# Will this change to a Trainium2 kernel pass its check?

The kernel runs 3 model parts in a row (llama1b, internvit, internlm) on the 8 cores of one Trainium2 chip. It is written with Tile and Bass and kept as a source tree under src/, which a build step joins into one file. The check builds it, runs it in the instruction-level simulator with the race detector on, and compares the outputs with a reference. The source before the change passes.

## The change

~~~diff
--- a/src/common/stream.py
+++ b/src/common/stream.py
@@ -24,6 +24,13 @@
                 for sem, (dst, src) in zip(sems, now):
                     engine.dma_start(out=dst, in_=src).then_inc(sem, 16)
         self.kit.weave.set(loaded.landed, costs.AFTER[DMA])
+    def small(self, loaded, parts, engine):
+        sem = self.kit.tc.alloc_semaphore(f"small{self.n}")
+        yield DMA, 0.1
+        with self.kit.tc.tile_critical(name=f"small{self.n}", done={(sem, 16 * len(parts)): [loaded.tile[:]]}):
+            for dst, src in parts:
+                engine.dma_start(out=dst, in_=src).then_inc(sem, 16)
+        self.kit.weave.set(loaded.landed, 2.0 + 0.4 * len(parts))
 def size_of(ap):
     n = 2
     for s in ap.shape:
--- a/src/common/vectors.py
+++ b/src/common/vectors.py
@@ -15,7 +15,7 @@
         self.parts.append((self.flat[at : at + rows, :], ap.rearrange("(r c) -> r c", c=P)))
     def load(self, engine):
         parts, self.parts = self.parts, []
-        yield from self.kit.stream.load(self.flat, parts, engine)
+        yield from self.kit.stream.small(self.flat, parts, engine)
     def add_own(self, name, vector):
         for m in range(2):
             self.add(f"{name}{m}", vector[self.kit.own(m)])
~~~

## Review

The diff replaces Stream.load by a new Stream.small in the vectors' load, with one semaphore for all parts. What does the existing Stream.load in src/common/stream.py do with semaphores and the critical section that small leaves out?

~~~text
$ cat -n src/common/stream.py | sed -n '1,60p'
1	from src.common import costs
2	from src.common.costs import DMA
3	from src.common.weave import Event
4	class Loaded:
5	    def __init__(self, tile):
6	        self.tile, self.landed = tile, Event()
7	    def __getitem__(self, key):
8	        return self.tile[key]
9	class Stream:
10	    def __init__(self, kit, ring):
11	        self.kit, self.n = kit, 0
12	        self.all = [kit.tc.alloc_semaphore(f"weights{i}") for i in range(ring)]
13	        self.sems = self.all
14	    def limit(self, n):
15	        self.sems = self.all[:n]
16	    def load(self, loaded, parts, engine=None):
17	        engine = engine or self.kit.nc.sync
18	        yield DMA, sum(size_of(src) for _, src in parts) / costs.LOAD_RATE[len(self.sems)]
19	        for i in range(0, len(parts), len(self.sems)):
20	            now = parts[i : i + len(self.sems)]
21	            sems = [self.sems[(self.n + k) % len(self.sems)] for k in range(len(now))]
22	            self.n += len(now)
23	            with self.kit.tc.tile_critical(name=f"load{self.n}", done={(sem, 16): [loaded.tile[:]] for sem in sems}):
24	                for sem, (dst, src) in zip(sems, now):
25	                    engine.dma_start(out=dst, in_=src).then_inc(sem, 16)
26	        self.kit.weave.set(loaded.landed, costs.AFTER[DMA])
27	def size_of(ap):
28	    n = 2
29	    for s in ap.shape:
30	        n *= s
31	    return n
32	def rows(ap):
33	    return ap.rearrange("(b p) c -> p b c", p=128)
34	def blocks(tile, src, n=1):
35	    return [(tile[:, b : b + n, :], src[:, b : b + n, :]) for b in range(0, src.shape[1], n)]
36	def pieces(tile, src, n, columns=256):
37	    return [(tile[:, b : b + n, c : c + columns], src[:, b : b + n, c : c + columns]) for c in range(0, src.shape[2], columns) for b in range(0, src.shape[1], n)]
38	class Columns:
39	    def __init__(self, kit, prefix, src):
40	        self.kit, self.prefix, self.src = kit, prefix, rows(src)
41	        self.n = self.src.shape[2] // 4
42	        self.tiles, self.landed = {}, [Event() for _ in range(4)]
43	    def load(self, q):
44	        t = Loaded(self.kit.tile(f"{self.prefix}{q}", [128, self.src.shape[1], self.n]))
45	        self.tiles[q], t.landed = t, self.landed[q]
46	        yield from self.kit.stream.load(t, blocks(t, self.src[:, :, self.n * q : self.n * (q + 1)], 4))
47	    def __getitem__(self, key):
48	        p, b, c = key
49	        q, at = divmod(c.start, self.n)
50	        return self.tiles[q][p, b, at : at + c.stop - c.start]
51	class Quarters:
52	    def __init__(self, kit, prefix, src, count):
53	        self.kit, self.prefix, self.src, self.n = kit, prefix, rows(src), count // 4
54	        self.tiles, self.landed = {}, {q: Event() for q in range(4)}
55	    def load(self, q):
56	        t = Loaded(self.kit.tile(f"{self.prefix}{q}", [128, self.n, self.src.shape[2]]))
57	        self.tiles[q], t.landed = t, self.landed[q]
58	        yield from self.kit.stream.load(t, pieces(t, self.src[:, self.n * q : self.n * (q + 1), :], self.n))
59	    def __getitem__(self, key):
60	        p, b, c = key
~~~

Stream.load takes ring semaphores, at most one DMA and 16 per semaphore in a critical section, and advances self.n; small leaves self.n alone and puts every part on one fresh semaphore with target 16 times the parts. How many parts does the vectors' load pass, and who writes or reads flat besides it?

~~~text
$ cat -n src/common/vectors.py | sed -n '1,60p'
1	from src.common.kit import BF16, F32, P
2	from src.common.sections import END, START, V
3	from src.common.stream import Loaded
4	ROWS = 64
5	BUFFERS = {"vec_rows": (256, START, V, 1), "vec_cols": (4 * ROWS, START, END, 1), "vec_cols16": (2 * ROWS, START, END, 1)}
6	class Vectors:
7	    def __init__(self, kit):
8	        self.kit, self.used, self.done, self.where, self.parts = kit, 0, 0, {}, []
9	        self.flat = Loaded(kit.tile("vec_rows", [ROWS, P]))
10	        self.cols, self.cols16 = kit.tile("vec_cols", [P, ROWS], F32), kit.tile("vec_cols16", [P, ROWS])
11	    def add(self, name, ap, rows=1):
12	        at = self.used
13	        self.where[name] = at
14	        self.used += rows
15	        self.parts.append((self.flat[at : at + rows, :], ap.rearrange("(r c) -> r c", c=P)))
16	    def load(self, engine):
17	        parts, self.parts = self.parts, []
18	        yield from self.kit.stream.load(self.flat, parts, engine)
19	    def add_own(self, name, vector):
20	        for m in range(2):
21	            self.add(f"{name}{m}", vector[self.kit.own(m)])
22	        self.where[name] = self.where[name + "0"]
23	    def finish(self):
24	        kit, n = self.kit, self.used
25	        yield self.flat.landed
26	        bank = yield from kit.bank((P, P), BF16)
27	        yield "PE", 0.1
28	        kit.nc.tensor.transpose(bank[:, :n], self.flat[:n, :], kit.consts.ident[:n, :n])
29	        yield "DVE", 0.3
30	        for t in (self.cols, self.cols16):
31	            kit.nc.vector.tensor_copy(t[:, self.done : n], bank[:, self.done : n])
32	        bank.give()
33	        self.done = n
34	    def column(self, name, row=0):
35	        at = self.where[name] + row
36	        return self.cols[:, at : at + 1]
37	    def column16(self, name, row=0):
38	        at = self.where[name] + row
39	        return self.cols16[:, at : at + 1]
40	    def spread(self, out, name, row=0):
41	        at, n = self.where[name] + row, self.done
42	        self.kit.nc.tensor.matmul(out, lhsT=self.kit.consts.ident[:n, at : at + 1].broadcast_to([n, P]), rhs=self.flat[:n, :], start=True, stop=True)
~~~

flat is the tile vec_rows; finish transposes rows 0 to used, and done and used suggest load can run more than once into the one tile. Where are the vectors loaded, added, finished and spread, and on which engine?

~~~text
$ grep -rnE 'vectors|Vectors|add_own|\.spread\(|vecs?\b|\.small\(' src
src/internvit/config.py:22:def add_vectors(vec, ins):
src/internvit/config.py:24:        vec.add("vit_" + v, ins[f"internvit_{v}"][:], FB if v == "b_up" else 1)
src/internvit/config.py:26:        vec.add("vit_" + v, ins[f"internvit_{v}"][:], KB)
src/internvit/mlp.py:27:    nc, vec, cols, n, spread = kit.nc, kit.vec, cfg.SPANS[span], cfg.width(span), Event()
src/internvit/mlp.py:32:    kit.weave.add(f"v spread {span}", kit.weave.then(stats.spread(), spread), (1, span))
src/internvit/mlp.py:46:    nc.vector.tensor_scalar(t[:], bank[:, :n], vec.column("vit_b_down"), vec.column("vit_ls_m"), OP.add, OP.mult)
src/internvit/fold.py:12:            lhsT = self.kit.vec.column16("vit_" + vector, b).broadcast_to([P, P])
src/internvit/fold.py:15:        kit, vec, n = self.kit, self.kit.vec, self.across
src/internvit/fold.py:25:            vec.spread(bank[:, f * P : f * P + P], "vit_" + self.own[f][0], self.own[f][1])
src/internvit/fold.py:30:        kit, nc, vec, w, n = self.kit, self.kit.nc, self.kit.vec, self.w, self.columns
src/internvit/fold.py:45:                rhs = vec.column16("vit_" + self.bias, b)
src/internvit/fold.py:50:                nc.vector.tensor_add(self.plus[:, f : f + 1], bank[:, f : f + 1], vec.column("vit_" + name, row))
src/internvit/fold.py:54:            nc.vector.scalar_tensor_tensor(w[:, b, :], in0=w[:, b, :], scalar=vec.column("vit_" + self.gain, b), in1=less[:], op0=OP.mult, op1=OP.add)
src/internvit/run.py:26:    yield s.vectors_made
src/internvit/out_proj.py:8:    nc, vec, cols, n = kit.nc, kit.vec, cfg.SPANS[span], cfg.width(span)
src/internvit/out_proj.py:16:    nc.vector.tensor_scalar(t[:], bank[:, :n], vec.column("vit_b_o"), vec.column("vit_ls_a"), OP.add, OP.mult)
src/schedule.py:1:from src.common import consts, vectors
src/schedule.py:15:    buffers = merge(consts.BUFFERS, vectors.BUFFERS, plan.BUFFERS, vit_plan.BUFFERS, lm_plan.BUFFERS)
src/internlm/mlp.py:24:    kit.nc.vector.tensor_scalar(out, x.out[:, b % 8, :], kit.vec.column("lm_g_m", b), None, OP.mult)
src/common/vectors.py:6:class Vectors:
src/common/vectors.py:19:    def add_own(self, name, vector):
src/llama1b/mlp.py:20:    kit.weave.add(f"spread {g}", kit.weave.then(stats.spread(), ready), EVACUATE)
src/llama1b/run.py:1:from src.common import consts, vectors
src/llama1b/run.py:16:        self.q_folded, self.kv_folded, self.tables_made, self.vectors_made, self.own_made = (Event() for _ in range(5))
src/llama1b/run.py:33:    kit.vec = vectors.Vectors(kit)
src/llama1b/run.py:34:    kit.vec.add("lm_g_m", kit.ins["internlm_g_m"][:], 16)
src/llama1b/run.py:35:    vit.add_vectors(kit.vec, kit.ins)
src/llama1b/run.py:36:    first.append((None, kit.vec.load(nc.scalar)))
src/llama1b/run.py:65:    kit.vec.add_own("llama_g_m", ins["llama1b_g_m"])
src/llama1b/run.py:66:    yield from kit.vec.load(kit.nc.sync)
src/llama1b/run.py:86:    yield from kit.vec.finish()
src/llama1b/run.py:144:    weave.set(s.vectors_made)
src/llama1b/out_proj.py:16:    kit.nc.scalar.activation(h[:, m, :], s.x_mid[m][:, cols], ACT.Copy, scale=kit.vec.column("llama_g_m", m))
~~~

Two loads of vec_rows appear: src/llama1b/run.py line 36 on scalar and line 66 on sync; one finish at line 86. What order does src/llama1b/run.py give these two loads and finish?

~~~text
$ cat -n src/llama1b/run.py | sed -n '10,89p'
10	G = range(config.GROUPS)
11	class State:
12	    def __init__(self):
13	        self.turned, self.projected, self.hidden_done, self.out_done = ([Event() for _ in G] for _ in range(4))
14	        self.kv_ready, self.q_ready = [Event() for _ in G], [[Event() for _ in range(2)] for _ in G]
15	        self.y_ready = [[Event() for _ in G] for _ in range(2)]
16	        self.q_folded, self.kv_folded, self.tables_made, self.vectors_made, self.own_made = (Event() for _ in range(5))
17	        self.opened_m, self.y1_made, self.sent_last, self.quiet, self.entered_lm = (Event() for _ in range(5))
18	        self.down_free, self.hid_free = [Event() for _ in range(2)], [Event() for _ in G]
19	        self.gate_up_free = [Event() for _ in range(4)]
20	        self.mixed = [Event() for _ in G]
21	        self.down = []
22	        self.hid, self.stats = [{} for _ in G], [None for _ in G]
23	def start(kit):
24	    nc, s, weave = kit.nc, State(), kit.weave
25	    both = (nc.sync, nc.scalar)
26	    gain = kit.tile("l_g_a", [P, config.KB])
27	    nc.scalar.dma_start(out=gain[:], in_=kit.ins["llama1b_g_a"][:].rearrange("(p b) -> p b", b=config.KB))
28	    first = [enter.x_tile(kit, b, both[b]) for b in range(2)]
29	    first += [weights.projection(kit, n, 64, both[i]) for i, n in enumerate("kv")]
30	    first.append(weights.projection(kit, "q", config.QW))
31	    first += [rope.raw_table(kit, n) for n in ("cos", "sin")]
32	    first += [enter.x_tile(kit, b) for b in range(2, config.TB)]
33	    kit.vec = vectors.Vectors(kit)
34	    kit.vec.add("lm_g_m", kit.ins["internlm_g_m"][:], 16)
35	    vit.add_vectors(kit.vec, kit.ins)
36	    first.append((None, kit.vec.load(nc.scalar)))
37	    x0, x1, wk, wv, s.wq, cos, sin, *more = (loaded for loaded, _ in first)
38	    s.x = [x0, x1, *more[:-1]]
39	    for _, load in first:
40	        for _, cost in load:
41	            weave.advance("DMA", cost)
42	    weave.now = 0.0
43	    nc.scalar.preload_act_table_set("exp_and_others")
44	    kit.consts = consts.Consts(kit)
45	    s.qkv = qkv.prepare(kit)
46	    weave.engines.update({"ACT": 3.0, DVE: 2.5, POOL: 5.0, PE: 1.0})
47	    s.wkv, s.tabs = kit.tile("l_wkv", [P, config.KB, P]), [kit.tile("l_tab", [P, config.T]) for _ in range(2)]
48	    weave.add("fold kv", weave.then(weights.fold_kv(kit, gain, wk, wv, s.wkv), s.kv_folded), (3, 0, 1, 0))
49	    weave.add("fold q", weave.then(weights.fold_q(kit, gain, s.wq), s.q_folded), (3, 0, 1, 1))
50	    weave.add("tables", tables(kit, s, (cos, sin)), (3, 0, 1, 2))
51	    for g in G:
52	        weave.add(f"group {g}", qkv.group(kit, s, g), (3, g))
53	    s.x_mid = [kit.tile(f"l_x_mid{m}", [P, config.T], F32) for m in range(2)]
54	    return s
55	def tables(kit, s, raws):
56	    yield from kit.weave.all((3, 0, 1, 2), [("table", rope.turn_table(kit, n, sign, t)) for n, sign, t in zip(raws, (1.0, -1.0), s.tabs)])
57	    kit.weave.set(s.tables_made)
58	def loads(kit, s):
59	    ins, stream = kit.ins, kit.stream
60	    s.gu = {n: Columns(kit, "l_" + n, ins["llama1b_w_" + n][:, :]) for n in ("gate", "up")}
61	    yield from s.gu["gate"].load(0)
62	    kit.rank = kit.nc.sync.partition_id()
63	    yield DMA, 4.0
64	    nat = enter.load_own(kit)
65	    kit.vec.add_own("llama_g_m", ins["llama1b_g_m"])
66	    yield from kit.vec.load(kit.nc.sync)
67	    s.wo, load = weights.output(kit)
68	    yield from load
69	    stream.limit(4)
70	    s.x_own = kit.tile("l_x_own", [P, 2, config.T])
71	    kit.weave.add("x own", own(kit, s, nat), (3, 0, 9))
72	    for name, q in (("up", 0), ("gate", 1), ("gate", 2), ("gate", 3)):
73	        yield from s.gu[name].load(q)
74	    for g in G:
75	        yield s.turned[g]
76	        yield from s.gu["up"].load(g + 1)
77	    for g in G:
78	        yield s.projected[g]
79	    for half in range(2):
80	        loaded, load = weights.down(kit, half)
81	        s.down.append(loaded)
82	        yield from load
83	def own(kit, s, nat):
84	    yield s.turned[1]
85	    yield from enter.turn_own(kit, nat, s.x_own)
86	    yield from kit.vec.finish()
87	def hidden(kit, s, g, h):
88	    if g:
89	        yield s.projected[2] if g == 1 else s.opened_m
~~~

Where do the docs speak of tile_critical and of done?

~~~text
$ grep -rnE 'tile_critical|alloc_semaphore|done=' docs
(library or docs, not printed)
~~~

run.py lines 33 to 41 trace the first vectors load on scalar, 65 and 66 the second on sync; finish is in own, added at 71 after it. The docs search pointed to 02-tile.md lines 118 to 173. What do sections with done demand of counts, shared semaphores and listed tiles?

~~~text
$ cat -n docs/trainium-docs/programming-models/02-tile.md | sed -n '116,178p'
(library or docs, not printed)
~~~

The page says that values in done= count from where the section is entered, and that an increment of a listed semaphore waits for the count of the previous section, unless it comes from another core. Does src/schedule.py trace in a fixed order?

~~~text
$ cat -n src/schedule.py | sed -n '1,80p'
1	from src.common import consts, vectors
2	from src.common.arena import Arena, merge
3	from src.common.exchange import Epochs
4	from src.common.output import Rows
5	from src.common.stream import Stream
6	from src.common.weave import Weave
7	from src.internlm import plan as lm_plan
8	from src.internlm import run as lm_run
9	from src.internvit import config as vit
10	from src.internvit import plan as vit_plan
11	from src.internvit import run as vit_run
12	from src.llama1b import plan
13	from src.llama1b import run as llama_run
14	def run(kit):
15	    buffers = merge(consts.BUFFERS, vectors.BUFFERS, plan.BUFFERS, vit_plan.BUFFERS, lm_plan.BUFFERS)
16	    fixed = {**plan.FIXED, **lm_plan.FIXED}
17	    with kit.tc.tile_pool(name="arena", bufs=1) as pool, kit.tc.psum_pool(name="banks", bufs=1) as psum:
18	        kit.weave = Weave()
19	        kit.arena = Arena(kit.weave, pool, psum, buffers, fixed)
20	        with kit.tc.manual_schedule():
21	            stages(kit)
22	def stages(kit):
23	    kit.epochs = Epochs(kit, 52)
24	    kit.stream = Stream(kit, 12)
25	    s = llama_run.start(kit)
26	    s.rows = [
27	        Rows(kit, "l_out_", kit.outs[0], {(g, half): (256 * g, 2, half) for g in range(3) for half in range(2)}, s.entered_lm),
28	        Rows(kit, "v_out_", kit.outs[1], {i: (c.start, (c.stop - c.start) // 128, 0) for i, c in enumerate(vit.SPANS)}, s.entered_lm),
29	    ]
30	    kit.weave.add("loads", llama_run.loads(kit, s), (0,))
31	    kit.weave.add("llama", llama_run.controller(kit, s), (0,))
32	    kit.weave.add("vit", vit_run.controller(kit, s), (0,))
33	    kit.weave.add("lm", lm_run.controller(kit, s), (0,))
34	    kit.weave.run()
~~~

The first load's part count depends on add_vectors in src/internvit/config.py, named by the listing of the vectors' uses. How many vectors does it add, and do the rows fit in the 64 of vec_rows?

~~~text
$ cat -n src/internvit/config.py | sed -n '1,40p'
1	from src.common.kit import CORES
2	T = 640
3	D = 1024
4	KB = D // 128
5	HEADS = 2
6	FF = 4096 // CORES
7	FB = FF // 128
8	EPS = 1e-6
9	SCALE = 0.125
10	TB = T // 128
11	SPANS = (slice(0, 128), slice(128, 384), slice(384, 640))
12	WIDEST = 256
13	C8 = ("core_a", "core_b", "hbm")
14	OWN = ("b_q", "b_k", "b_v", "b_o", "ls_a", "b_up", "b_down", "ls_m")
15	WHOLE = ("g_a", "b_a", "g_m", "b_m")
16	def spec():
17	    out = {f"internvit_{v}": (C8,) for v in OWN}
18	    for w in ("w_q", "w_k", "w_v", "w_o", "w_up"):
19	        out[f"internvit_{w}"] = (None, C8)
20	    out["internvit_w_down"] = (C8, None)
21	    return out
22	def add_vectors(vec, ins):
23	    for v in OWN:
24	        vec.add("vit_" + v, ins[f"internvit_{v}"][:], FB if v == "b_up" else 1)
25	    for v in WHOLE:
26	        vec.add("vit_" + v, ins[f"internvit_{v}"][:], KB)
27	def width(span):
28	    return SPANS[span].stop - SPANS[span].start
~~~

The first load has 1 + 8 + 4 = 13 parts, 16 + 11 + 32 = 59 rows, so small's target is 16 times 13 = 208; the second has 2 parts. Open: other tenants of vec_rows bytes, ids, rotation of the ring. How does src/common/arena.py place and hand over vec_rows?

~~~text
$ cat -n src/common/arena.py | sed -n '1,80p'
1	import random
2	from src.common.kit import BF16, F32
3	from src.common.weave import Ring
4	SBUF = 212800
5	BANK = 2048
6	def merge(*tables):
7	    out = {}
8	    for t in tables:
9	        assert not out.keys() & t.keys(), out.keys() & t.keys()
10	        out |= t
11	    return out
12	def pack(buffers, fixed, order):
13	    placed, out = [], {}
14	    def put(name, at):
15	        size, first, last, _ = buffers[name]
16	        placed.append((at, at + size, first, last))
17	        out.setdefault(name, []).append(at)
18	    for name, at in fixed.items():
19	        for one in at if isinstance(at, list) else [at]:
20	            put(name, one)
21	    for name in order:
22	        size, first, last, _ = buffers[name]
23	        busy = sorted((a, b) for a, b, f, l in placed if f <= last and first <= l)
24	        at = 0
25	        for a, b in busy:
26	            if at + size <= a:
27	                break
28	            at = max(at, b)
29	        put(name, at)
30	    return out, max(b for _, b, _, _ in placed)
31	def place(buffers, fixed):
32	    names = [n for n, b in buffers.items() if n not in fixed for _ in range(b[3])]
33	    weight = {n: b[0] * (b[2] - b[1] + 1) for n, b in buffers.items()}
34	    for seed in range(400):
35	        shake = random.Random(seed).random
36	        order = sorted(names, key=lambda n: -weight[n] * (1 + (shake() if seed else 0.0)))
37	        out, top = pack(buffers, fixed, order)
38	        if top <= SBUF:
39	            return out
40	    raise AssertionError(f"the plan does not fit; the last order needs {top} bytes")
41	class Held:
42	    def __init__(self, arena, ring, slot, tile):
43	        self.arena, self.ring, self.slot, self.tile = arena, ring, slot, tile
44	        self.shape = tile.shape
45	    def __getitem__(self, key):
46	        return self.tile[key]
47	    def give(self, after=None):
48	        if after is None:
49	            self.arena.weave.give(self.ring, self.slot)
50	        else:
51	            self.ring.put(after.landed.time, self.slot)
52	class Arena:
53	    def __init__(self, weave, pool, psum, buffers, fixed):
54	        self.weave, self.pool, self.psum = weave, pool, psum
55	        self.sizes = {n: ((b[0] + 31) // 32 * 32, *b[1:]) for n, b in buffers.items()}
56	        self.at = place(self.sizes, fixed)
57	        self.rings = {n: Ring(at) for n, at in self.at.items()}
58	        self.banks, self.count = {"any": Ring(range(8)), "pair": Ring(())}, 0
59	    def make(self, name, offset, shape, dtype):
60	        size = 4 if dtype == F32 else 2
61	        for s in shape[1:]:
62	            size *= s
63	        assert size <= self.sizes[name][0], (name, size)
64	        self.count += 1
65	        return self.pool.tile(shape, dtype, name=f"{name}_{self.count}", offset=offset)
66	    def tile(self, name, shape, dtype):
67	        return self.make(name, self.rings[name].take(), shape, dtype)
68	    def again(self, name, copy, shape, dtype=BF16):
69	        return self.make(name, self.at[name][copy], shape, dtype)
70	    def take(self, name, shape, dtype):
71	        ring = self.rings[name]
72	        slot = yield ring
73	        return Held(self, ring, slot, self.make(name, slot, shape, dtype))
74	    def pair_up(self, pairs):
75	        for a, b in pairs:
76	            self.banks["any"].move((a, b), self.banks["pair"], [a])
77	    def split(self, firsts):
78	        for a in firsts:
79	            self.banks["pair"].move((a,), self.banks["any"], [a, a + 1])
80	    def bank(self, ring, shape, dtype):
~~~

Arena lines 59 to 67 make vec_rows a pool tile with its own offset, and Epochs takes the number 52 in schedule.py. What do the docs state about how many semaphore ids exist?

~~~text
$ grep -rnE '[0-9]+ (kernel |hardware |free )?semaphores|semaphores? (per|ids?|left|free|budget|limit)|out of semaphores|semaphore id|DMA completion semaphores|semaphore (value|maxim|max)' docs/trainium-docs
(library or docs, not printed)
~~~

The overview page names 256 hardware semaphores per core. Open: the byte sharing after stage V. The vit stages read vec_rows by spread. How does src/internvit/run.py order fold, the spread reads, vectors_made and the new tiles of its stage?

~~~text
$ cat -n src/internvit/run.py | sed -n '1,80p'
1	from src.common.costs import POOL
2	from src.common.exchange import Exchange
3	from src.common.kit import F32, P
4	from src.common.weave import Event
5	from src.internlm import mlp as lm_mlp
6	from src.internlm import weights as lm_weights
7	from src.internvit import attn, config, enter, mlp, out_proj, qkv, weights
8	from src.internvit.fold import Folded
9	from src.llama1b import run as llama_run
10	SPANS = range(len(config.SPANS))
11	def chained(*stages):
12	    for one in stages:
13	        yield from one
14	def after(events, stage):
15	    for event in events:
16	        yield event
17	    yield from stage
18	def fewer(kit, s):
19	    yield s.sent_last
20	    kit.stream.limit(3)
21	def entered(kit, s, x, span, h_out):
22	    yield s.y_ready[0][span]
23	    yield from enter.send(kit, x[:, config.SPANS[span]], h_out)
24	def controller(kit, s):
25	    weave = kit.weave
26	    yield s.vectors_made
27	    x = s.y[:, 0, 128:]
28	    hs = enter.exchanges(kit, "v0_")
29	    yield POOL, 0.3
30	    kit.epochs.open(*s.recv0, *s.recv1, *hs)
31	    weave.set(s.opened_m)
32	    for i in SPANS:
33	        weave.add(f"v enter {i}", entered(kit, s, x, i, hs[i]), (1, i))
34	    yield s.hidden_done[1]
35	    (wqkv, load_qkv), (wo, load_o) = weights.qkv(kit), weights.weight(kit, "o")
36	    w = {"o": wo}
37	    w["up"], load_up = weights.weight(kit, "up")
38	    kit.stream.limit(12)
39	    s.lm_gate_up = lm_weights.gate_up(kit)
40	    weave.add("v load qkv", chained(load_qkv, load_o, load_up, lm_weights.quarters(s.lm_gate_up, s.gate_up_free)), (10, 0))
41	    over = enter.over(kit)
42	    fold = Folded(kit, "vq", wqkv, 384, "g_a", "b_a", [("b_q", 0), ("b_k", 0), ("b_v", 0)], across=256)
43	    folded = Event()
44	    weave.add("v fold qkv", weave.then(fold.stage(), folded), (6, 0))
45	    yield s.hidden_done[2]
46	    w["down"], load_down = weights.weight(kit, "down")
47	    weave.add("v load mlp", chained(load_down, lm_weights.down(kit, s)), (10, 1))
48	    weave.add("v fewer loads", fewer(kit, s), (0,))
49	    fold_up = Folded(kit, "vu", w["up"], 512, "g_m", "b_m", [("b_up", f) for f in range(4)])
50	    folded_up = Event()
51	    weave.add("v fold up", weave.then(fold_up.stage(), folded_up), (6, 1))
52	    qkv_t = qkv.prepare(kit)
53	    projected = [Event() for _ in SPANS]
54	    for i in SPANS:
55	        weave.add(f"v qkv {i}", weave.then(qkv.stage(kit, i, hs[i], over, fold, folded, qkv_t), projected[i]), (2, i))
56	    weave.add("l second halves", llama_run.second_halves(kit, s), (7,))
57	    for event in projected:
58	        yield event
59	    yield from attended(kit, s, w, over, fold, fold_up, folded_up, qkv_t, x)
60	def attended(kit, s, w, over, fold_qkv, fold, folded, qkv_t, x):
61	    weave = kit.weave
62	    kit.arena.pair_up([(4, 5), (6, 7)])
63	    mix = kit.tile("v_mix", [P, 1, config.T])
64	    mixes = [Exchange(kit.tile(f"v_mix_all{i}", [P, config.KB, config.width(i)])[:]) for i in SPANS]
65	    hs = enter.exchanges(kit, "v1_")
66	    recv = [Exchange(kit.tile("v_recv0", [P, 8, config.width(0)])[:]), Exchange(None), Exchange(None)]
67	    ended, opened_w = [Event() for _ in SPANS], Event()
68	    for i in SPANS:
69	        weave.add(f"v attn {i}", weave.then(attn.stage(kit, i, qkv_t, mix, mixes[i], fold_qkv.plus[:, 2:3]), ended[i]), (2, i))
70	    yield POOL, 0.3
71	    kit.epochs.open(*mixes, *hs, recv[0])
72	    x_mid, y = kit.tile("v_x_mid", [P, config.T], F32), kit.tile("v_y", [P, config.T])
73	    done = [Event() for _ in SPANS]
74	    s.y1, s.y1_ready = y, done
75	    for i in SPANS:
76	        weave.add(f"v out {i}", out_proj.stage(kit, i, w, mixes[i], x, x_mid, hs[i], s.mixed[i], s.quiet if i == 2 else Event()), (1, i))
77	        one = mlp.stage(kit, i, (3, i), w, fold, folded, hs[i], over, x_mid, y, recv[i], done[i])
78	        weave.add(f"v mlp {i}", after([opened_w], one) if i else one, (3, i))
79	    weave.set(s.y1_made)
80	    for event in [*ended, *s.hid_free[:2], *s.y_ready[1][:2]]:
~~~

fold.py line 25 spreads vec_rows and lines 12 and 45 read columns after vectors_made. Which waits in src/internvit/fold.py place those reads before tiles that may take the bytes later?

~~~text
$ cat -n src/internvit/fold.py | sed -n '1,63p'
1	from src.common import costs
2	from src.common.costs import DVE, PE, mm
3	from src.common.kit import ACT, F32, OP, P
4	from src.internvit import config as cfg
5	class Folded:
6	    def __init__(self, kit, name, w, columns, gain, bias, own, across=0):
7	        self.kit, self.w, self.columns, self.gain, self.bias, self.own, self.across = kit, w, columns, gain, bias, own, across
8	        self.plus = kit.tile(name + "_plus", [P, columns // P], F32)
9	        self.row = kit.tile(name + "_row", [P, across], F32) if across else None
10	    def sums(self, bank, vector, n):
11	        for b in range(cfg.KB):
12	            lhsT = self.kit.vec.column16("vit_" + vector, b).broadcast_to([P, P])
13	            self.kit.nc.tensor.matmul(bank, lhsT=lhsT, rhs=self.w[:, b, :n], start=b == 0, stop=b == cfg.KB - 1)
14	    def bias_row(self):
15	        kit, vec, n = self.kit, self.kit.vec, self.across
16	        bank = yield from kit.bank()
17	        yield PE, mm((cfg.KB + 1) * n)
18	        self.sums(bank[:, :n], self.bias, n)
19	        yield "ACT", costs.act(n)
20	        kit.nc.scalar.copy(self.row[:], bank[:, :n])
21	        bank.give()
22	        bank = yield from kit.bank()
23	        yield PE, mm(n)
24	        for f in range(n // P):
25	            vec.spread(bank[:, f * P : f * P + P], "vit_" + self.own[f][0], self.own[f][1])
26	        yield DVE, costs.dve(n)
27	        kit.nc.vector.tensor_add(self.row[:], self.row[:], bank[:, :n])
28	        bank.give()
29	    def stage(self):
30	        kit, nc, vec, w, n = self.kit, self.kit.nc, self.kit.vec, self.w, self.columns
31	        yield w.landed
32	        if self.across:
33	            yield from self.bias_row()
34	        less = yield from kit.take("v_less", [P, n], F32)
35	        bank = yield from kit.bank()
36	        yield PE, mm(cfg.KB * n)
37	        self.sums(bank[:, :n], self.gain, n)
38	        yield "ACT", costs.act(n)
39	        nc.scalar.activation(less[:], bank[:, :n], ACT.Copy, scale=-1.0 / cfg.D)
40	        bank.give()
41	        bank = yield from kit.bank()
42	        for f in range(self.across // P, n // P):
43	            yield PE, cfg.KB * 0.06
44	            for b in range(cfg.KB):
45	                rhs = vec.column16("vit_" + self.bias, b)
46	                nc.tensor.matmul(bank[:, f : f + 1], lhsT=w[:, b, f * P : f * P + P], rhs=rhs, start=b == 0, stop=b == cfg.KB - 1)
47	        yield DVE, 0.15 * len(self.own)
48	        for f, (name, row) in enumerate(self.own):
49	            if f >= self.across // P:
50	                nc.vector.tensor_add(self.plus[:, f : f + 1], bank[:, f : f + 1], vec.column("vit_" + name, row))
51	        bank.give()
52	        for b in range(cfg.KB):
53	            yield DVE, costs.dve(n)
54	            nc.vector.scalar_tensor_tensor(w[:, b, :], in0=w[:, b, :], scalar=vec.column("vit_" + self.gain, b), in1=less[:], op0=OP.mult, op1=OP.add)
55	        less.give()
56	    def rows(self, out, h, f, n):
57	        yield PE, mm(n * cfg.KB)
58	        for b in range(cfg.KB):
59	            self.kit.nc.tensor.matmul(out, lhsT=self.w[:, b, f * P : f * P + P], rhs=h[:, b, :], start=b == 0, stop=b == cfg.KB - 1)
60	    def tokens(self, out, h, at):
61	        yield PE, mm(self.columns * cfg.KB)
62	        for b in range(cfg.KB):
63	            self.kit.nc.tensor.matmul(out, lhsT=h[:, b, at : at + P], rhs=self.w[:, b, :], start=b == 0, stop=b == cfg.KB - 1)
~~~

fold.py lines 24 to 27 spread before folded, and run.py of vit waits for projected before the tiles of attended. The id budget stays open with two more ids beside 12 and 52. The counts and tile waits are closed by read lines; the changed ring rotation is likely harmless. Does the changed kernel pass the check?

## Verdict

1. Vectors.load now uses Stream.small: one new semaphore per load, target 16 times the parts, instead of ring semaphores at 16 each.
2. Count: config.py lines 14 to 26 and run.py line 34 give 1 + 8 + 4 = 13 parts, so the first target is 208; add_own gives 2 parts, target 32. Each target is the complete total, so no partial set of DMAs meets it. The two loads hold different semaphores.
3. Memory: both sections list vec_rows, an arena pool tile (arena.py line 65). The Tile page says that, with done=, a body instruction waits for earlier work on the tensors that it accesses, and that code which comes later and depends on what the body does with a listed tile waits for that tile's value. The loads write rows 0 to 58 and 59 to 60, within 64; finish and spread read afterwards.
4. Trace order: finish stands in own, added at run.py line 71 behind the second load at 66. The spread reads precede folded, and vit run.py lines 57 to 59 wait for projected before the tiles of attended. schedule.py line 20 sets manual order.
5. Ring: self.n no longer advances by 13 and 2, so later loads rotate differently. An increment on a reused semaphore waits for the earlier count, which points backward in trace, so a cycle is unlikely.
6. Open: Tile's own semaphore use was not totalled. Two more ids beside 12 and 52 likely fit. This weighs most, yet the likely result is a pass.

Forecast: passes.

## The check

~~~text
tile_stack_llama1b_internvit_internlm.py: 41 modules, 1850 lines
Relative error of output 0 in the simulator: 4.237e-03
Relative error of output 1 in the simulator: 5.211e-03
Relative error of output 2 in the simulator: 6.735e-03
1 passed
~~~

## What the pass rests on

The changed kernel passed, with relative errors of 4.237e-03, 5.211e-03 and 6.735e-03; the open id budget did not fail. The full target of 16 times the parts is the guard likely to matter most. Where in lib do messages of SemaphoreRace state when a wait that a partial total meets is reported?

~~~text
$ grep -rnE 'SemaphoreRace|semaphore race|largest listed|RaceCondition' lib/concourse
(library or docs, not printed)
~~~

The rule for a listed value below the body's total decides whether the build refuses a smaller target. Where do the docs speak of the race detector or of SemaphoreRace?

~~~text
$ grep -rnE 'SemaphoreRace|RaceCondition|race detector' docs
(library or docs, not printed)
~~~

The lib lines pointed to race_detector.pyi, where SemaphoreRace is a kind of RaceCondition, and line 141 speaks of proof of completion; the docs lines gave no rule for a smaller listed value. What does race_detector.pyi around lines 100 to 170 say of waits and increments?

~~~text
$ cat -n lib/concourse/race_detector.pyi | sed -n '95,165p'
(library or docs, not printed)
~~~

The lines of race_detector.pyi describe proof of a DMA's completion by ring order, but not the rule for partial totals. The open question is what the run reports when the listed value of small covers one DMA's 16 instead of all parts.

The listed value of 16 times the number of parts in Stream.small is the total that all DMAs of the section add: 208 for 13 parts and 32 for 2. With 16 listed instead, the transpose at vectors.py line 28 waits for a count that increments of several DMAs can meet, while some rows may still be in flight. The build likely accepts the smaller value, since the body adds more than it, and the race detector should then report a semaphore race.

~~~diff
--- a/src/common/stream.py
+++ b/src/common/stream.py
@@ -27,7 +27,7 @@
     def small(self, loaded, parts, engine):
         sem = self.kit.tc.alloc_semaphore(f"small{self.n}")
         yield DMA, 0.1
-        with self.kit.tc.tile_critical(name=f"small{self.n}", done={(sem, 16 * len(parts)): [loaded.tile[:]]}):
+        with self.kit.tc.tile_critical(name=f"small{self.n}", done={(sem, 16): [loaded.tile[:]]}):
             for dst, src in parts:
                 engine.dma_start(out=dst, in_=src).then_inc(sem, 16)
         self.kit.weave.set(loaded.landed, 2.0 + 0.4 * len(parts))
~~~

Semaphore race: the build likely accepts the kernel, and in the run the race detector should raise SemaphoreRace at the wait for 16 on a small semaphore, which increments of different DMAs can meet.

~~~text
tile_stack_llama1b_internvit_internlm.py: 41 modules, 1850 lines
E   AssertionError: tile_critical(done=...) (traced at src/common/stream.py:30): the body adds 208 to Sem113 (small12), but done= lists 16
1 failed
~~~

## Why

In src/common/stream.py, Stream.small gives each load of vec_rows its own semaphore and lists 16 times the number of parts, the total that its DMAs add: 208 for 13 parts, 32 for 2. The changed kernel passed with that. The failed try, which altered only the listed value, bears out that the build checks it against that total; other hazards were not isolated.

The verdict was right, but the try slipped in expecting the build to accept 16. The build stopped with an AssertionError: the body adds 208 to Sem113 (small12), but done= lists 16. No SemaphoreRace was shown.

In these runs, sections of stream.py whose listed values equalled what their bodies added to each semaphore passed, and one listing 16 against 208 was refused.

Read before the verdict: src/common/stream.py:1-60, src/common/vectors.py:1-60, src/llama1b/run.py:10-89, docs/trainium-docs/programming-models/02-tile.md:116-178, src/schedule.py:1-80, src/internvit/config.py:1-40, src/common/arena.py:1-80, src/internvit/run.py:1-80, src/internvit/fold.py:1-63.
